# Will this change to a Trainium2 kernel pass its check?

The kernel runs 3 model parts in a row (aimv2, helium, llama1b) on the 8 cores of one Trainium2 chip. It is written with Tile and Bass and kept as a source tree under src/, which a build step joins into one file. The check builds it, runs it in the instruction-level simulator with the race detector on, and compares the outputs with a reference. The source before the change passes.

## The change

~~~diff
--- a/src/schedule.py
+++ b/src/schedule.py
@@ -28,45 +28,44 @@
         helium.turn_weights(K, 0)
         helium.mix(K, 0)
         aimv2.spread(K, 1)
+        llama.pairs(K, "K")
         aimv2.close(K)
-        aimv2.rows(K, 1)
-        llama.pairs(K, "K")
+        llama.keys(K, range(8))
         helium.scout(K)
         helium.send(K, 0)
-        aimv2.result(K, 0)
-        aimv2.result(K, 1)
         helium.project(K, 1)
-        helium.turn(K, 1)
-        llama.keys(K, range(0, 4))
-        helium.scores(K, 1)
-        llama.keys(K, range(4, 8))
-        helium.divide(K, 1)
         llama.merge(K)
         llama.gain(K)
-        K.warm(10)
+        K.warm(4)
         llama.project(K)
+        aimv2.rows(K, 1)
+        for h in range(2):
+            aimv2.result(K, h)
+        helium.turn(K, 1)
+        llama.place(K)
+        llama.pairs(K, "V")
+        helium.scores(K, 1)
+        llama.scores(K)
+        llama.exponents(K)
+        helium.project(K, 2)
+        helium.divide(K, 1)
         helium.turn_weights(K, 1)
-        helium.project(K, 2)
+        llama.divide(K)
+        llama.turn_weights(K)
         helium.mix(K, 1)
         helium.send(K, 1)
-        llama.place(K)
         helium.turn(K, 2)
-        llama.pairs(K, "V")
-        llama.scores(K)
-        llama.exponents(K)
+        llama.mix(K)
         helium.scores(K, 2)
-        llama.divide(K)
         helium.output(K, 0)
-        llama.turn_weights(K)
         helium.divide(K, 2)
         helium.turn_weights(K, 2)
         helium.mix(K, 2)
         helium.send(K, 2)
-        llama.mix(K)
-        helium.output(K, 1)
         store(K, outs[0][:, :].rearrange("(i p) n -> p i n", p=128), K.A["a_y0A"][:, :, :])
         store_block(K, outs, 0)
         llama.output(K)
+        helium.output(K, 1)
         helium.output(K, 2)
         store_block(K, outs, 1)
         llama.total(K)
~~~

## Review

The change reorders calls in src/schedule.py: llama.keys and llama.project move ahead of aimv2.rows(K, 1) and aimv2.result, and llama.mix moves ahead of helium.scores(K, 2). What does the whole schedule look like around these calls?

~~~text
$ cat -n src/schedule.py | sed -n '1,80p'
1	from src.aimv2 import config as a_config
2	from src.aimv2 import stages as aimv2
3	from src.common import consts, kit
4	from src.helium import config as h_config
5	from src.helium import stages as helium
6	from src.llama1b import config as l_config
7	from src.llama1b import stages as llama
8	def run(tc, ins, outs):
9	    K = kit.Kit(tc, ins, (consts.TENSORS, a_config.TENSORS, h_config.TENSORS, l_config.TENSORS),
10	                a_config.RECEIVED + h_config.RECEIVED + l_config.RECEIVED)
11	    with K.exchanges():
12	        aimv2.attention(K)
13	        llama.constants(K)
14	        aimv2.output(K)
15	        aimv2.first_up(K)
16	        aimv2.down(K, 0, 0)
17	        aimv2.down(K, 0, 1)
18	        aimv2.second_up(K)
19	        aimv2.last_loads(K)
20	        aimv2.down(K, 1, 0)
21	        aimv2.down(K, 1, 1)
22	        K.warm(12)
23	        helium.project(K, 0)
24	        helium.turn(K, 0)
25	        helium.scores(K, 0)
26	        helium.divide(K, 0)
27	        aimv2.rows(K, 0)
28	        helium.turn_weights(K, 0)
29	        helium.mix(K, 0)
30	        aimv2.spread(K, 1)
31	        aimv2.close(K)
32	        aimv2.rows(K, 1)
33	        llama.pairs(K, "K")
34	        helium.scout(K)
35	        helium.send(K, 0)
36	        aimv2.result(K, 0)
37	        aimv2.result(K, 1)
38	        helium.project(K, 1)
39	        helium.turn(K, 1)
40	        llama.keys(K, range(0, 4))
41	        helium.scores(K, 1)
42	        llama.keys(K, range(4, 8))
43	        helium.divide(K, 1)
44	        llama.merge(K)
45	        llama.gain(K)
46	        K.warm(10)
47	        llama.project(K)
48	        helium.turn_weights(K, 1)
49	        helium.project(K, 2)
50	        helium.mix(K, 1)
51	        helium.send(K, 1)
52	        llama.place(K)
53	        helium.turn(K, 2)
54	        llama.pairs(K, "V")
55	        llama.scores(K)
56	        llama.exponents(K)
57	        helium.scores(K, 2)
58	        llama.divide(K)
59	        helium.output(K, 0)
60	        llama.turn_weights(K)
61	        helium.divide(K, 2)
62	        helium.turn_weights(K, 2)
63	        helium.mix(K, 2)
64	        helium.send(K, 2)
65	        llama.mix(K)
66	        helium.output(K, 1)
67	        store(K, outs[0][:, :].rearrange("(i p) n -> p i n", p=128), K.A["a_y0A"][:, :, :])
68	        store_block(K, outs, 0)
69	        llama.output(K)
70	        helium.output(K, 2)
71	        store_block(K, outs, 1)
72	        llama.total(K)
73	        store_block(K, outs, 2)
74	        store(K, outs[2][:, :], K.A["l_y2"][:, :])
75	def store(K, out, src):
76	    with K.tc.If(K.pid == 0):
77	        K.nc.sync.dma_start(out=out, in_=src)
78	def store_block(K, outs, i):
79	    store(K, outs[1][i * 128:(i + 1) * 128, :], K.A[f"h_y1A{i}"][:, :, :].rearrange("p r n -> p (r n)"))
~~~

The schedule has 79 lines and its imports split into aimv2, helium, llama1b and common; run() calls the llama stages at src/schedule.py lines 13 to 72. What do the llama stages moved by the change do, and in which shared structures?

~~~text
$ cat -n src/llama1b/stages.py | sed -n '1,57p'
1	from src.llama1b import cache, loads
2	from src.llama1b import mix as mixing
3	from src.llama1b import output as projection
4	from src.llama1b import project as projections
5	from src.llama1b import rope
6	from src.llama1b import scores as scoring
7	def constants(K):
8	    with K.section("llama1b_constants") as (nc, A, L, W, R):
9	        cache.constants(nc, A, L)
10	def pairs(K, which):
11	    with K.section("llama1b_pairs") as (nc, A, L, W, R):
12	        for c in range(2):
13	            cache.pairs(nc, A, L, W, which, c)
14	def keys(K, which):
15	    with K.section("llama1b_keys") as (nc, A, L, W, R):
16	        for a in which:
17	            cache.turn(nc, A, L, R, a)
18	def merge(K):
19	    with K.section("llama1b_merge") as (nc, A, L, W, R):
20	        cache.angles(nc, A, L, W)
21	        for which in ("k", "v"):
22	            cache.merge(nc, A, L, W, which)
23	def gain(K):
24	    with K.section("llama1b_gain") as (nc, A, L, W, R):
25	        projections.gain(nc, A, L)
26	        L.dve.hold(nc.sync, 1)
27	        W.depth = 12
28	        loads.cache(nc, A, W, K.ins, "V")
29	        loads.output(nc, A, W, K.ins)
30	def project(K):
31	    with K.section("llama1b_project") as (nc, A, L, W, R):
32	        rope.turn(nc, A, L, R, *projections.run(nc, A, L, R))
33	def place(K):
34	    with K.section("llama1b_place") as (nc, A, L, W, R):
35	        rope.place(nc, A, L, R)
36	def scores(K):
37	    with K.section("llama1b_scores") as (nc, A, L, W, R):
38	        K.held = scoring.run(nc, A, L, R)
39	def exponents(K):
40	    with K.section("llama1b_exponents") as (nc, A, L, W, R):
41	        scoring.exponents(nc, A, L, R, *K.held)
42	def divide(K):
43	    with K.section("llama1b_divide") as (nc, A, L, W, R):
44	        scoring.divide(nc, A, L)
45	def turn_weights(K):
46	    with K.section("llama1b_turn") as (nc, A, L, W, R):
47	        mixing.turn(nc, A, L, R)
48	def mix(K):
49	    with K.section("llama1b_mix") as (nc, A, L, W, R):
50	        mixing.run(nc, A, L, R)
51	def output(K):
52	    with K.section("llama1b_output") as (nc, A, L, W, R):
53	        projection.parts(nc, A, L, R)
54	    K.X.to_first([K.A["l_rp"][:, :]], lambda r: [(K.A["l_rp"][16 * r:16 * r + 16, :], K.A["l_yp"][:, :])])
55	def total(K):
56	    with K.section("llama1b_total") as (nc, A, L, W, R):
57	        projection.total(nc, A, L, R, projection.residual(nc, A, L, R))
~~~

The stages of src/llama1b/stages.py pass through nc, A, L, W and R, with K.held between scores and exponents, and gain sets W.depth to 12 after L.dve.hold. Which tiles, counts and rings does src/llama1b/cache.py use in pairs, turn and merge?

~~~text
$ cat -n src/llama1b/cache.py | sed -n '1,26p'
1	from src.common import consts, evac
2	def constants(nc, A, L):
3	    L.pool.up(nc.gpsimd.memset(A["l_Q"][:, :], 0.0))
4	    L.pool.up(nc.gpsimd.memset(A["l_ones"][:, :], 1.0))
5	    L.pool.last(A["l_Q"], A["l_ones"])
6	def angles(nc, A, L, W):
7	    W.hold(nc.gpsimd, ("l_cs", 0), ("l_cs", 1))
8	    for c in range(2):
9	        L.pool.up(nc.gpsimd.tensor_copy(out=A["l_cos"][:, c, :], in_=A["l_cs"][:, 0, :]))
10	        L.pool.up(nc.gpsimd.tensor_scalar_mul(A["l_sin"][:, c, :], A["l_cs"][:, 1, :], 1.0 if c else -1.0))
11	    L.pool.last(A["l_cs"], A["l_cos"], A["l_sin"])
12	def merge(nc, A, L, W, which):
13	    W.hold(nc.vector, "l_w" + which)
14	    at = 256 if which == "k" else 320
15	    L.dve.up(nc.vector.tensor_copy(out=A["l_w"][:, :, at:at + 64], in_=A["l_w" + which][:, :, :]))
16	    L.dve.last(A["l_w"], A["l_w" + which])
17	def pairs(nc, A, L, W, which, c):
18	    W.hold(nc.vector, ("l_" + which, 2 * c), ("l_" + which, 2 * c + 1))
19	    out = A["l_K2"][:, 4 * c:4 * c + 4, :, :, :] if which == "K" else A[f"l_V2{c}"][:, :, :, :, :]
20	    src = A["l_" + which][:, 8 * c:8 * c + 8, :, :].rearrange("p (a two) j e -> p a two j e", two=2)
21	    L.dve.up(nc.vector.tensor_copy(out=out.rearrange("p a j two e -> p a two j e"), in_=src))
22	    L.dve.last(A["l_" + which], A["l_K2" if which == "K" else f"l_V2{c}"])
23	def turn(nc, A, L, R, a):
24	    evac.turned(nc, A, L, R, "act", [A["l_K2"][:, a, j, :, :].rearrange("p two e -> p (two e)") for j in range(4)],
25	                consts.get(A, "ident"), 128, 128, A["l_KT"][:, a, :])
26	    L.ends(A, pe="l_K2 consts", act="l_KT")
~~~

The llama stages delegate to helpers that take the names A, L, W and R from K.section. What are A, L, W and R, and what does src/common/kit.py do when a section is entered?

~~~text
$ cat -n src/common/kit.py | sed -n '1,28p'
1	from contextlib import contextmanager
2	from concourse.mybir import EngineType as E
3	from src.common import arena, consts, exchange, lanes, pe, ring, stream
4	class Kit:
5	    def __init__(self, tc, ins, tables, received):
6	        self.tc, self.nc, self.ins, self.received = tc, tc.nc, ins, received
7	        self.A = arena.Arena(self.nc)
8	        self.A.plan(*tables)
9	        self.table = self.nc.inline_tensor(consts.table(), "consts")
10	        self.L = lanes.Lanes(tc, 12)
11	        self.W, self.R = stream.Stream(self.nc, self.A, self.L), ring.Ring(self.A, range(7))
12	        self.X, self.pid, self.held = None, None, None
13	    @contextmanager
14	    def exchanges(self):
15	        ordered = {E.PE, E.DVE, E.Pool, E.SP}
16	        self.nc.gpsimd.memset(self.A["l_rp"][:, :], 0.0)
17	        with self.tc.manual_schedule(engines=ordered), exchange.opened(self.tc, [self.A[n][:] for n in self.received], 29) as self.X:
18	            yield
19	    def warm(self, count):
20	        with self.section("warm") as (nc, A, L, W, R):
21	            pe.warm(nc, A, L, count)
22	    @contextmanager
23	    def section(self, name):
24	        with self.L.section(name):
25	            self.W.open()
26	            self.R.open()
27	            self.A.ready.clear()
28	            yield self.nc, self.A, self.L, self.W, self.R
~~~

cache.py lines 17 to 26 use l_K2, l_KT, W.hold and L.dve.up; kit.py lines 10 to 28 show Lanes, Stream, Ring over range(7), manual order on PE, DVE, Pool and SP, and ready cleared per section. How do lanes count and wait?

~~~text
$ cat -n src/common/lanes.py | sed -n '1,37p'
1	from contextlib import contextmanager
2	class Lane:
3	    def __init__(self, home, name):
4	        self.home, self.sem, self.n, self.seen = home, home.tc.alloc_semaphore(name), 0, {}
5	    def up(self, ins, by=1):
6	        ins.then_inc(self.sem, by)
7	        self.n += by
8	        return self.n
9	    def hold(self, engine, n):
10	        if n > self.seen.get(engine.engine, 0):
11	            engine.wait_ge(self.sem, n)
12	            self.seen[engine.engine] = n
13	    def last(self, *tensors):
14	        self.home.done.setdefault((self.sem, self.n), []).extend(t[:] for t in tensors)
15	class Lanes:
16	    def __init__(self, tc, loads):
17	        self.tc, self.done = tc, None
18	        self.pe, self.act, self.dve, self.pool = (Lane(self, n) for n in ("pe", "act", "dve", "pool"))
19	        self.loads = [Lane(self, f"load{i}") for i in range(loads)]
20	    def engine(self, nc, on):
21	        return (nc.vector, self.dve) if on == "dve" else (nc.scalar, self.act)
22	    def ends(self, A, **names):
23	        for lane, text in names.items():
24	            if text:
25	                getattr(self, lane).last(*(A[name] for name in text.split()))
26	    @contextmanager
27	    def section(self, name):
28	        lanes = [self.pe, self.act, self.dve, self.pool, *self.loads]
29	        for lane in lanes:
30	            lane.n, lane.seen = 0, {}
31	        self.done = {}
32	        with self.tc.tile_critical(name=name, done=self.done):
33	            yield
34	            for lane in lanes:
35	                if lane.n:
36	                    self.done.setdefault((lane.sem, lane.n), [])
37	        self.done = None
~~~

Lanes.section resets lane counts and opens tile_critical with a done map of tensors released at each count (lanes.py lines 27 to 37). kit.py line 11 builds Ring over the arena with range(7), so PSUM banks rotate. How does src/common/ring.py take and give banks, and does a bank carry over from one section to the next?

~~~text
$ cat -n src/common/ring.py | sed -n '1,21p'
1	class Ring:
2	    def __init__(self, A, banks):
3	        self.A, self.banks, self.at, self.credit, self.kept = A, banks, 0, {}, set()
4	    def open(self):
5	        self.credit = {}
6	    def take(self, engine):
7	        while self.banks[self.at % len(self.banks)] in self.kept:
8	            self.at += 1
9	        bank = self.banks[self.at % len(self.banks)]
10	        self.at += 1
11	        if bank in self.credit:
12	            lane, n = self.credit.pop(bank)
13	            lane.hold(engine, n)
14	        return bank
15	    def keep(self, bank):
16	        self.kept.add(bank)
17	        return bank
18	    def free(self, bank, lane):
19	        self.kept.discard(bank)
20	        self.credit[bank] = (lane, lane.n)
21	        lane.last(self.A.banks[bank])
~~~

ring.py keeps banks across sections. The change also moves aimv2.rows(K, 1) and result behind llama.project. What do close, rows, result and spread do, and which exchange steps and semaphores do they use?

~~~text
$ cat -n src/aimv2/stages.py | sed -n '46,111p'
46	    for h in range(2):
47	        K.X.move(K.A[f"a_hmT{h}"][:, :, :, :], K.A[f"a_hm{h}"][:, :, :], repeat="R p k t -> S p R k t")
48	    with K.section("helium_fold_q") as (nc, A, L, W, R):
49	        fold.gains(nc, A, L, W)
50	        fold.chunks(nc, A, L, W, "q", range(8))
51	        L.ends(A, dve="h_g2 h_g")
52	        angles.turn(nc, A, L, R)
53	        pe.warm(nc, A, L, 28)
54	def send(K, h, p):
55	    K.X.move(K.A[f"a_rp{h}{p}"][:, :, :, :], K.A[f"a_yp{h}{p}"][:, :, :, :].rearrange("p s k t -> p (s k t)"), f"parts{h}",
56	             rearrange="R p (S k t) -> S p R k t", sizes=dict(R=8, S=8, k=4, t=32))
57	def down(K, h, p):
58	    with K.section(f"aimv2_down{h}{p}") as (nc, A, L, W, R):
59	        hidden.down(nc, A, L, R, h, p, 0)
60	        if h == 0:
61	            fold.chunks(nc, A, L, W, "v", (2 * p, 2 * p + 1))
62	        L.ends(A, pe=f"a_wd a_hid{h}")
63	    send(K, h, p)
64	def first_up(K):
65	    with K.section("aimv2_up0") as (nc, A, L, W, R):
66	        for n, (h, m) in enumerate(((0, 0), (0, 1), (0, 2), (1, 0))):
67	            hidden.up(nc, A, L, R, h, m)
68	            fold.chunks(nc, A, L, W, "k", (2 * n, 2 * n + 1))
69	        L.ends(A, pe="a_wg a_wu a_hmT0 a_hmT1", act="a_sil0 a_sil1", dve="a_sil1 a_hid1")
70	def spread(K, i):
71	    K.X.move(K.A[f"a_uT{i}"][:, :, :, :], K.A[f"a_u{i}"][:, :, :], repeat="R p k t -> S p R k t")
72	def second_up(K):
73	    with K.section("aimv2_up1") as (nc, A, L, W, R):
74	        for m in (1, 2):
75	            hidden.up(nc, A, L, R, 1, m)
76	            fold.chunks(nc, A, L, W, "v", (2 * m + 2, 2 * m + 3))
77	        nc.scalar.preload_act_table_set(norms.TABLES)
78	        pe.warm(nc, A, L, 6)
79	        for p in range(2):
80	            s = closing.reduce(nc, A, L, R, 0, p)
81	        pe.warm(nc, A, L, 2)
82	        closing.norm(nc, A, L, R, 0, s)
83	        L.ends(A, pe="a_wg a_wu a_hmT1 a_rp00 a_rp01 a_sq0 ones consts", act="a_sil1 a_y0 a_sq0 a_rs0 eps",
84	               dve="a_y0 a_rs0 a_x1")
85	    spread(K, 0)
86	def last_loads(K):
87	    K.X.settle("mix")
88	    with K.section("last_loads") as (nc, A, L, W, R):
89	        for which in ("k", "v"):
90	            l_loads.side(nc, A, W, K.ins, which)
91	        l_loads.weights(nc, A, W, K.ins)
92	def close(K):
93	    with K.section("aimv2_close") as (nc, A, L, W, R):
94	        for p in range(2):
95	            s = closing.reduce(nc, A, L, R, 1, p)
96	        closing.norm(nc, A, L, R, 1, s)
97	        L.ends(A, pe="a_rp10 a_rp11 a_sq1 ones consts", act="a_y1 a_sq1 a_rs1 eps", dve="a_y1 a_rs1 a_x1")
98	    spread(K, 2)
99	def rows(K, h):
100	    K.X.settle(f"parts{h}")
101	    with K.section(f"aimv2_rows{h}") as (nc, A, L, W, R):
102	        closing.rows(nc, A, L, R, h)
103	        L.ends(A, pe=f"a_y{h} consts")
104	    blocks = 2 - h
105	    K.X.move(K.A[f"h_x2{h}"][:, :, :], K.A[f"a_rows{h}"][0:16 * blocks, :, :].rearrange("t c n -> t (c n)"),
106	             rearrange="R (i t) (S n) -> S (R t) i n", sizes=dict(i=blocks, t=16, S=8))
107	def result(K, h):
108	    y0, rows, blocks = K.A["a_y0A"], K.A[f"a_rows{h}"], config.BLOCKS[2 * h:2 * h + 2]
109	    def pairs(r):
110	        return [(y0[16 * r:16 * r + 16, block, :], rows[16 * j:16 * j + 16, 0, :]) for j, block in enumerate(blocks)]
111	    K.X.to_first([y0[:, block, :] for block in blocks], pairs)
~~~

aimv2/stages.py shows K.X.move, K.X.settle and to_first around rows, result, spread and close, so the exchange order of a move changes against the others. How does src/common/exchange.py count, wait and queue its moves?

~~~text
$ cat -n src/common/exchange.py | sed -n '1,51p'
1	from contextlib import contextmanager
2	from concourse.mybir import EngineType as E
3	from concourse.replica_groups import get_cc_xor_peer_info
4	GROUPS = [list(range(8))]
5	NODE = 128
6	def peer(core, distance):
7	    return get_cc_xor_peer_info(core, distance)
8	def engines(rank):
9	    return bin(peer(rank, rank).peer_dma_mask).count("1")
10	class Exchange:
11	    def __init__(self, tc, handle):
12	        self.tc, self.handle, self.used = tc, handle, 0
13	        self.groups, self.arms = {}, (self.slot(), [])
14	    def slot(self):
15	        self.used += 1
16	        return self.handle.sems[self.used - 1]
17	    def move(self, out, src, group="last", alone=False, **pattern):
18	        arrived = self.slot()
19	        read, sources = self.groups.get(group) or self.groups.setdefault(group, (self.slot(), []))
20	        inc = self.handle.remote_dma_broadcast_einops(out, src, remote_sem=arrived, local_sem=read, **pattern)
21	        self.handle.wait_inc(arrived, inc, acquire=[out], block_collective=alone)
22	        sources.append(src)
23	    def settle(self, group):
24	        read, sources = self.groups.pop(group)
25	        self.handle.wait_inc(read, self.tc.nc.gpsimd.remote_dma_broadcast_local_sem_inc * len(sources),
26	                             acquire_for_writing=sources, block_collective=True)
27	    def to_first(self, out, pairs):
28	        arrived, (read, sent) = self.slot(), self.arms
29	        total = sum(engines(r) * len(pairs(r)) for r in range(8))
30	        for arm in self.tc.SwitchCoreId([E.Pool], n=NODE):
31	            rank = arm.logical % 8
32	            to = peer(arm.logical, rank)
33	            for dst, src in pairs(rank):
34	                self.handle.remote_dma(dst, src, remote_sem=arrived, local_sem=read, pid=to.peer_pid,
35	                                       routing_id=to.peer_routing_id, dma_engine_mask=to.peer_dma_mask)
36	            if rank == 0:
37	                self.handle.wait_inc(arrived, total, acquire=out)
38	        sent.append(pairs)
39	    def close(self):
40	        self.settle("last")
41	        read, sent = self.arms
42	        for arm in self.tc.SwitchCoreId([E.Pool], n=NODE):
43	            rank = arm.logical % 8
44	            sources = [src for pairs in sent for _, src in pairs(rank)]
45	            self.handle.wait_inc(read, engines(rank) * len(sources), acquire_for_writing=sources, block_collective=True)
46	@contextmanager
47	def opened(tc, outs, count):
48	    with tc.collective(replica_groups=GROUPS, shared_outs=outs, sems=count) as handle:
49	        exchange = Exchange(tc, handle)
50	        yield exchange
51	        exchange.close()
~~~

exchange.py lines 17 to 37 give each move its own slot, a settle that waits on the group's send count, and waits on arrival. The change puts helium.project(K, 1) before aimv2.rows(K, 1). Which inputs and tiles do project, turn, scores, mix and send take in helium/stages.py?

~~~text
$ cat -n src/helium/stages.py | sed -n '1,42p'
1	from src.helium import attend as attention
2	from src.helium import output as projection
3	from src.helium import qkv, rope
4	def project(K, i):
5	    with K.section(f"helium_qkv{i}") as (nc, A, L, W, R):
6	        for first in (0, 2):
7	            qkv.pair(nc, A, L, R, i, first, "dve" if first else "act")
8	        L.ends(A, pe=f"a_uT{i} h_fq h_fk h_fv", act="h_qb", dve="h_qb")
9	def turn(K, i):
10	    with K.section(f"helium_rope{i}") as (nc, A, L, W, R):
11	        rope.turn(nc, A, L, R, i)
12	        qkv.values(nc, A, L, R, i)
13	        L.ends(A, pe="h_qb consts", act="h_v", dve="h_qb h_t2 h_qr h_csT")
14	def scores(K, i):
15	    with K.section(f"helium_scores{i}") as (nc, A, L, W, R):
16	        attention.exponents(nc, A, L, R, i, attention.scores(nc, A, L, R, i))
17	        L.ends(A, pe="h_qr consts", act=f"h_p{i} h_stat{i}", dve=f"h_stat{i}")
18	def divide(K, i):
19	    with K.section(f"helium_divide{i}") as (nc, A, L, W, R):
20	        attention.divide(nc, A, L, i)
21	        L.ends(A, dve=f"h_p{i} h_stat{i}")
22	def turn_weights(K, i):
23	    with K.section(f"helium_turn{i}") as (nc, A, L, W, R):
24	        attention.turn(nc, A, L, R, i)
25	        L.ends(A, pe=f"h_p{i} consts", act=f"h_pT{i}", dve=f"h_pT{i}" if i == 2 else "")
26	def mix(K, i):
27	    with K.section(f"helium_mix{i}") as (nc, A, L, W, R):
28	        attention.mix(nc, A, L, R, i, i == 0)
29	        L.ends(A, pe=f"h_v h_pT{i}")
30	    if i == 0:
31	        K.X.move(K.A["h_scoutA"][:, :, :, :], K.A["h_scout"][:, :, :], repeat="R p h t -> S p R h t")
32	def send(K, i):
33	    K.X.move(K.A[f"h_mixA{i}"][:, :, :, :], K.A[f"h_mix{i}"][:, :, :], repeat="R p h t -> S p R h t")
34	def scout(K):
35	    with K.section("helium_scout") as (nc, A, L, W, R):
36	        projection.scout(nc, A, L, R)
37	    K.X.move(K.A["h_x3A"][:, :, :, :], K.A["h_x3"][:, :, :], alone=True, repeat="R p n t -> S p R n t")
38	def output(K, i):
39	    with K.section(f"helium_output{i}") as (nc, A, L, W, R):
40	        projection.block(nc, A, L, R, i)
41	    y1 = K.A[f"h_y1A{i}"]
42	    K.X.to_first([y1[:, :, :]], lambda r: [(y1[:, r, :], K.A[f"h_y1{i}"][:, :])])
~~~

helium/stages.py lines 4 to 42 keep the helium order of tiles h_qb, h_qr, h_v. Hazard left: PSUM banks that stay in use. The llama key turns evacuate PSUM through src/common/evac.py (cache.py line 24). How does evac.leave or evac.turned take, wait for and free a bank, and by which lane?

~~~text
$ cat -n src/common/evac.py | sed -n '1,23p'
1	from concourse import mybir
2	from src.common import pe
3	COPY = mybir.ActivationFunctionType.Copy
4	def copy(nc, L, on, out, in_, scale=1.0):
5	    if on == "act":
6	        return L.act.up(nc.scalar.activation(out=out, in_=in_, func=COPY, scale=scale))
7	    assert scale == 1.0
8	    return L.dve.up(nc.vector.tensor_copy(out=out, in_=in_))
9	def leave(nc, A, L, R, on, bank, at, out, in_, scale=1.0):
10	    engine, lane = L.engine(nc, on)
11	    L.pe.hold(engine, at)
12	    n = copy(nc, L, on, out, in_, scale)
13	    R.free(bank, lane)
14	    return lane, n
15	def product(nc, A, L, R, on, pairs, rows, columns, out):
16	    bank = R.take(nc.tensor)
17	    psum = A.f32(bank)[0:rows, 0:columns]
18	    return leave(nc, A, L, R, on, bank, L.pe.up(pe.group(nc, psum, pairs)), out, psum)
19	def turned(nc, A, L, R, on, blocks, ident, rows, width, out, view=None, **sizes):
20	    bank = R.take(nc.tensor)
21	    psum = A.f32(bank)[0:rows, 0:len(blocks) * width]
22	    at = L.pe.up(pe.turn(nc, [psum[:, c * width:(c + 1) * width] for c in range(len(blocks))], blocks, ident))
23	    return leave(nc, A, L, R, on, bank, at, out, psum.rearrange(view, **sizes) if view else psum)
~~~

evac.leave holds the evacuating engine on PE and frees the bank on that engine's lane. The h_x21 move of rows(K, 1) now follows helium.scout: which of h_x20 and h_x21 do scout and block read?

~~~text
$ cat -n src/helium/output.py | sed -n '1,21p'
1	from concourse import mybir
2	from src.common import consts, evac, pe
3	ALU = mybir.AluOpType
4	def scout(nc, A, L, R):
5	    bank = R.take(nc.tensor)
6	    out = A.f32(bank)[:, 0:32]
7	    for n in range(2):
8	        pairs = [(A["h_wo"][:, j, n::2], A["h_scoutA"][:, j // 2, j % 2, :]) for j in range(16)]
9	        last = pe.group(nc, out[:, n * 16:(n + 1) * 16], [(A["h_x20"][0:32, 0, n::2], consts.get(A, "odd", 32))] + pairs)
10	    evac.leave(nc, A, L, R, "dve", bank, L.pe.up(last), A["h_x3"][:, :, :], out.rearrange("p (n t) -> p n t", n=2))
11	    L.dve.last(A["h_x3"])
12	    L.pe.last(A["h_wo"], A["h_scoutA"], A["h_x20"], A["consts"])
13	def block(nc, A, L, R, i):
14	    bank, x2 = R.take(nc.tensor), A[f"h_x2{i // 2}"]
15	    out = A.f32(bank)[:, 0:256]
16	    n = L.pe.up(pe.group(nc, out, ((A[f"h_mixA{i}"][:, j // 2, j % 2, :], A["h_wo"][:, j, :]) for j in range(16))))
17	    L.pe.hold(nc.vector, n)
18	    L.dve.up(nc.vector.tensor_tensor(out=A[f"h_y1{i}"][:, :], in0=out, in1=x2[:, i % 2, :], op=ALU.add))
19	    R.free(bank, L.dve)
20	    L.dve.last(A[f"h_y1{i}"], x2)
21	    L.pe.last(A["h_wo"], A[f"h_mixA{i}"])
~~~

Scout reads h_x20, which rows(K, 0) sends, at output.py line 9 and enters it in L.pe.last at line 12, and block reads h_x21 for i = 2 only. qkv.pair is called by helium.project, and helium.project(K, 1) now runs ahead of rows(K, 1). What does every line of src/helium/qkv.py do with banks, a_uT and h_v?

~~~text
$ grep -rnE . src/helium/qkv.py
1:from src.common import consts, evac, pe
2:HEADS = (("h_fk", 0), ("h_fq", 0), ("h_fq", 128), ("h_fv", 0))
3:def pair(nc, A, L, R, i, first, on):
4:    u, tok = A[f"a_uT{i}"], slice(i * 128, (i + 1) * 128)
5:    bank = R.take(nc.tensor)
6:    psum = A.f32(bank)[:, 0:256].rearrange("p (c t) -> p c t", c=2)
7:    for c in range(2):
8:        name, at = HEADS[first + c]
9:        last = pe.group(nc, psum[:, c, :].rearrange("p (r t) -> p r t", r=8),
10:                        ((A[name][:, k, at:at + 128], u[:, :, k, :]) for k in range(8)))
11:    evac.leave(nc, A, L, R, on, bank, L.pe.up(last), A["h_qb"][:, first:first + 2, tok], psum)
12:def values(nc, A, L, R, i):
13:    evac.turned(nc, A, L, R, "act", [A["h_qb"][:, 3, i * 128:(i + 1) * 128]], consts.get(A, "ident"), 128, 128, A["h_v"][:, i, :])
~~~

helium/qkv.py frees each bank after its last read. How tile_critical treats reused semaphores and early done entries stays open, weighed as likely safe. The order inside the llama chain is kept; in the helium chain project(K, 2) moves ahead of divide(K, 1) and turn_weights(K, 1). Does the check on the changed kernel agree with that reading?

## Verdict

1. The change interleaves the llama and helium chains differently, moves aimv2.rows(K, 1) and result behind llama.project, and joins the keys into one section; the aimv2 and llama chains keep their own order, while helium.project(K, 2) moves ahead of helium.divide(K, 1) and helium.turn_weights(K, 1).
2. Early readers: project(1) reads a_uT1 (qkv.py line 4), sent by spread(1) before it. scout reads h_x20 (output.py line 9), sent by rows(K, 0). h_x21 serves block 2 (line 14), which still follows. Closed.
3. Banks: the eighth key turn reuses a bank of seven, and ring.py lines 11 to 13 hold PE on the ACT credit.
4. Sends: each arrival has its own slot (exchange.py line 18). The settle counts local sends, and it still precedes the first branch with sends, result(0).
5. Open: tile_critical's reuse of semaphores was not shown, and pe.warm was not read. These weigh most; they likely hold, since the done entries read match the last accesses. It passes.

Forecast: passes.

## The check

~~~text
tile_stack_aimv2_helium_llama1b.py: 43 modules, 1365 lines
Relative error of output 0 in the simulator: 3.955e-03
Relative error of output 1 in the simulator: 6.541e-03
Relative error of output 2 in the simulator: 7.869e-03
1 passed
~~~

## What the pass rests on

The changed kernel passed with errors below 8e-03 in all three outputs. The change puts eight key turns into one section, so the eighth reuses the bank of the first in the ring of seven. Does the library say how the race detector judges a write over a PSUM bank being read?

~~~text
$ grep -rnE 'RaceCondition|race detector|vector clock|happens.before' docs
(library or docs, not printed)
~~~

The docs grep answered: docs/trainium-docs/memories/02-psum.md line 206 has the detector raise PsumBankConflict for unordered accesses of two engines to one PSUM bank and quadrant. The attempt drops the credit on which PE waits before the eighth key turn. Does the check then report that conflict between PE and ACT?

The joined llama.keys section makes eight turns on a ring of seven banks, so turn 7 takes the bank of turn 0. The credit that ring.py line 20 stores makes PE wait at lines 11 to 13 for the ACT copy of turn 0. In the former two sections of four turns no bank came round. Clearing the credits before turn 7 removes that one PE wait, and PE should transpose into the bank with no order after the ACT read: a data race, likely reported as a PSUM bank conflict.

~~~diff
--- a/src/llama1b/cache.py
+++ b/src/llama1b/cache.py
@@ -21,6 +21,8 @@
     L.dve.up(nc.vector.tensor_copy(out=out.rearrange("p a j two e -> p a two j e"), in_=src))
     L.dve.last(A["l_" + which], A["l_K2" if which == "K" else f"l_V2{c}"])
 def turn(nc, A, L, R, a):
+    if a == 7:
+        R.credit.clear()
     evac.turned(nc, A, L, R, "act", [A["l_K2"][:, a, j, :, :].rearrange("p two e -> p (two e)") for j in range(4)],
                 consts.get(A, "ident"), 128, 128, A["l_KT"][:, a, :])
     L.ends(A, pe="l_K2 consts", act="l_KT")
~~~

Data race: the build likely succeeds, and the race detector stops the run with a PSUM bank conflict or RaceCondition between the PE transpose of turn 7 and the ACT copy of turn 0 in llama1b_keys.

~~~text
tile_stack_aimv2_helium_llama1b.py: 43 modules, 1367 lines
E   concourse.bass_interp.WorkerRaceCondition: Worker process crashed during simulation: 1 (exit code 1), 2 (exit code 1), 3 (exit code 1), 4 (exit code 1), 5 (exit code 1), 6 (exit code 1), 7 (exit code 1), 8 (exit code 1)
E   Worker 1 raised bass_rust.PsumBankConflict: PSUM bank conflict (core 0): PE WRITE(bank3) and the earlier Activation READ(bank3) both use PSUM bank 3, partitions 0-31, and nothing orders them: the earlier instruction is Activation instruction #59 and engine PE is only synchronized with Activation instructions through #58. Two engines may not access one 2048-byte PSUM bank within the same 32-partition quadrant at the same time, reads included and whether or not their bytes overlap (here partitions 0-127 on Activation and 0-127 on PE): the bank is one single-ported RAM per partition and the hardware does not arbitrate. On trn2 the NEFF runs to completion and NRT reports TRAINIUM_NC_ERROR_TYPE_PSUM_COLLISION (NRT_EXEC_COMPLETED_WITH_ERR, code 1004), a colliding read can return corrupted data and a colliding Activation or DVE write is mostly dropped; measured for every pairing of a PE write, an Activation read or write and a DVE read or write in one block, clean across quadrants and across banks. Order the two with a semaphore wait, or put them on different banks. (neuron-cc's schedul
E   Prior Instruction I-1526 : ACT Activation wait:S[collective_1_88]>=16 out=[dt.bfloat16@timed_kernel/l_KT_120_set:[[4096, 128], [1, 512]]] in=[dt.float32@bank3_set:[[512, 128], [1, 512]], 0, 1, 0] func=ActivationFunctionType.Copy  update:S[act]++1 layer=timed_kernel
E   Current Instruction I-1563 :  PE Matmult out=[dt.float32@bank3_set:[[512, 128], [1, 128]]] in=[dt.bfloat16@timed_kernel/consts_155_set:[[736, 128], [1, 128]], dt.bfloat16@timed_kernel/l_K2_108_set+3584:[[4096, 128], [1, 128]]] start_tensor_calc=True stop_tensor_calc=True tile_size=(128, 128) tile_position=(0, 0)  layer=timed_kernel
E   Prior READ AP: PhysicalAccessPattern(ap=[[512, 128], [1, 512]], offset=0, dtype=dt.float32, dynamic_ap_info=None, memref='bank3', memsetref='bank3_set', shape_register=None, bass_ap=None)
E   Current WRITE AP: PhysicalAccessPattern(ap=[[512, 128], [1, 128]], offset=0, dtype=dt.float32, dynamic_ap_info=None, memref='bank3', memsetref='bank3_set', shape_register=None, bass_ap=None)
E   Prior Instruction Traceback:
E     File "test_sim_stack_aimv2_helium_llama1b.py", line 1161, in test_tile_stack_aimv2_helium_llama1b
E       _rtest()
E     File "test_sim_stack_aimv2_helium_llama1b.py", line 867, in test_tile_stack_aimv2_helium_llama1b
E       _ret = tile_stack_aimv2_helium_llama1b_kernel(tc, ins, outs)
E     File "src/main.py:14, in tile_stack_aimv2_helium_llama1b_kernel
E       schedule__run(tc, ins, outs)
E     File "src/schedule.py:33, in schedule__run
E       llama1b_stages__keys(K, range(8))
E     File "src/llama1b/stages.py:17, in llama1b_stages__keys
E       llama1b_cache__turn(nc, A, L, R, a)
E     File "src/llama1b/cache.py:26, in llama1b_cache__turn
E       common_evac__turned(nc, A, L, R, "act", [A["l_K2"][:, a, j, :, :].rearrange("p two e -> p (two e)") for j in range(4)],
E     File "src/common/evac.py:23, in common_evac__turned
E       return common_evac__leave(nc, A, L, R, on, bank, at, out, psum.rearrange(view, **sizes) if view else psum)
E     File "src/common/evac.py:12, in common_evac__leave
E       n = common_evac__copy(nc, L, on, out, in_, scale)
E     File "src/common/evac.py:6, in common_evac__copy
E       return L.act.up(nc.scalar.activation(out=out, in_=in_, func=common_evac__COPY, scale=scale))
E   Current Instruction Traceback:
E     File "test_sim_stack_aimv2_helium_llama1b.py", line 1161, in test_tile_stack_aimv2_helium_llama1b
E       _rtest()
E     File "test_sim_stack_aimv2_helium_llama1b.py", line 867, in test_tile_stack_aimv2_helium_llama1b
E       _ret = tile_stack_aimv2_helium_llama1b_kernel(tc, ins, outs)
E     File "src/main.py:14, in tile_stack_aimv2_helium_llama1b_kernel
E       schedule__run(tc, ins, outs)
E     File "src/schedule.py:33, in schedule__run
E       llama1b_stages__keys(K, range(8))
E     File "src/llama1b/stages.py:17, in llama1b_stages__keys
E       llama1b_cache__turn(nc, A, L, R, a)
E     File "src/llama1b/cache.py:26, in llama1b_cache__turn
E       common_evac__turned(nc, A, L, R, "act", [A["l_K2"][:, a, j, :, :].rearrange("p two e -> p (two e)") for j in range(4)],
E     File "src/common/evac.py:22, in common_evac__turned
E       at = L.pe.up(common_pe__turn(nc, [psum[:, c * width:(c + 1) * width] for c in range(len(blocks))], blocks, ident))
E     File "src/common/pe.py:9, in common_pe__turn
E       last = nc.tensor.matmul(out, src, ident, start=True, stop=True)
E   (The other workers' errors are in this exception's `raised`, and on stderr.)
1 failed
~~~

## Why

The change joins the llama.keys turns into one section of eight, while the Ring made in src/common/kit.py has seven banks, so turn 7 takes the bank of turn 0. R.free in src/common/ring.py stores the ACT lane's count as that bank's credit, and R.take makes PE wait on the act semaphore for it. With the credits cleared before turn 7 in src/llama1b/cache.py, the run stopped with PsumBankConflict: a PE write to bank3 unordered after the ACT read that fills l_KT. The runs do not isolate the rest of the reordering, such as helium.project(K, 2) ahead of helium.divide(K, 1). In these sources, four key turns per section took no bank twice; with eight, the run that kept the credit wait passed and the run without it failed.

Read before the verdict: src/schedule.py:1-80, src/llama1b/stages.py:1-57, src/llama1b/cache.py:1-26, src/common/kit.py:1-28, src/common/lanes.py:1-37, src/common/ring.py:1-21, src/aimv2/stages.py:46-111, src/common/exchange.py:1-51, src/helium/stages.py:1-42, src/common/evac.py:1-23, src/helium/output.py:1-21.
